# Will this change to a Trainium2 kernel pass its check?

The kernel runs 3 model parts in a row (internlm, longf, tinymoe) on the 8 cores of one Trainium2 chip. It is written with Tile and Bass and kept as a source tree under src/, which a build step joins into one file. The check builds it, runs it in the instruction-level simulator with the race detector on, and compares the outputs with a reference. The source before the change passes.

## The change

~~~diff
--- a/src/internlm/loads.py
+++ b/src/internlm/loads.py
@@ -17,11 +17,11 @@
     yield x[0]
     yield from projection_loads(k, plan, 0, (1, 2))
     yield x[1]
+    yield from projection_loads(k, plan, 1, (1, 2))
     yield from angle_loads(k, plan, 0)
-    yield from projection_loads(k, plan, 1, (1, 2))
+    yield x[2]
     yield from projection_loads(k, plan, 0, (0,))
     yield from projection_loads(k, plan, 1, (0,))
-    yield x[2]
     yield from angle_loads(k, plan, 1)
     yield from x[3:]
 def output_loads(k, plan, core):
--- a/src/internlm/plan.py
+++ b/src/internlm/plan.py
@@ -7,12 +7,11 @@
         a = k.arena
         tiles = range(TILES)
         self.x = [a.sbuf("x", [P, WIDTH], BF16, C + 4096 * i, "load-attn1") for i in tiles]
-        size, at, self.w = STEPS // CHUNKS, C + 20_480, []
-        for c in range(CHUNKS):
-            self.w.append([])
-            for name, width in WEIGHTS:
-                self.w[c].append(a.sbuf(name, [P, size, width], BF16, at, "load-attn1"))
-                at += size * width * 2
+        s, self.w = k.area(C + 20_480, C + 36_864), [[None] * len(WEIGHTS) for _ in range(CHUNKS)]
+        for w in (1, 2, 0):
+            for c in range(CHUNKS):
+                name, width = WEIGHTS[w]
+                self.w[c][w] = s.take(name, [P, STEPS // CHUNKS, width], BF16, "load-attn1" if w else "load-attn2")
         self.xT = Ring(a, "xT", [P, STEPS, P], BF16, A, 2, "attn1")
         s = k.area(GATHERED, D + 36_864)
         self.near_parts = {i: s.take("near_parts", [P, READ], BF16, "load-attn2") for i in tiles if i}
@@ -22,7 +21,7 @@
         self.y_near = {i: s.take("y_near", [P, READ], BF16, "load-attn2") for i in tiles if i}
         self.y_rows = {i: s.take("y_rows", [ROWS, READ], BF16, "attn1-ffn2") for i in tiles if i}
         self.x_rows = s.take("x_rows", [OWN, WIDTH], BF16, "load-crit2")
-        self.first_xT = a.sbuf("first_xT", [P, STEPS, P], BF16, s.at, "attn1")
+        self.first_xT = a.sbuf("first_xT", [P, STEPS, P], BF16, s.at, "attn1-attn2")
         self.y_far = s.take("y_far", [OWN, FAR], BF16, "crit2-moe")
         self.y_first = s.take("y_first", [ROWS, READ], BF16, "crit2-moe")
         self.far = k.nc.dram_tensor("far", [CORES, OWN, FAR], BF16)
--- a/src/score.py
+++ b/src/score.py
@@ -20,6 +20,8 @@
 flip_query = step("flip_query")
 weigh = step("weigh")
 flip_weights = step("flip_weights")
+begin_weights = step("begin_weights")
+end_weights = step("end_weights")
 mix = step("mix")
 near_part = step("near_part")
 near_sum = step("near_sum")
@@ -67,23 +69,24 @@
 load_lower = step("load_lower")
 INTERNLM = (
     spread_gain(), wake(20), scale(0), flip(0), stats(0), load_w_o(), load_biases(), load_rows(), load_lift(1),
-    kv(0, 0), scale(1), flip(1), stats(1), scale(2), kv(0, 1), turn_key(), load_heads(), late_consts(),
-    kv(1, 0), flip(2), kv(1, 1), flip_key(), q(1, 0), stats(2), q(1, 1), scale(3), turn(1), stats(3),
-    kv(2, 0), flip(3), kv(2, 1), flip_heads(1), q(2, 0), weigh(1), q(2, 1), scale(4), turn(2),
-    kv(3, 0), flip_weights(1), kv(3, 1), flip_heads(2), mix(1), q(3, 0), weigh(2), near_part(1), q(3, 1), turn(3), stats(4),
-    flip(4), flip_weights(2), kv(4, 0), flip_heads(3), mix(2), weigh(3), kv(4, 1), near_part(2), near_sum(1), q(4, 0), q(4, 1),
-    flip_weights(3), turn(4), mix(3), q(0, 0), near_part(3), q(0, 1), mark(1), load_lift(0, after=1), load_lower(0),
+    kv(0, 0), scale(1), flip(1), stats(1), kv(0, 1), turn_key(), scale(2), load_heads(),
+    kv(1, 0), kv(1, 1), flip_key(), flip(2), stats(2), q(1, 0), q(1, 1), scale(3), turn(1),
+    kv(2, 0), flip(3), stats(3), kv(2, 1), flip_heads(1), q(2, 0), weigh(1), q(2, 1), scale(4), turn(2), late_consts(),
+    kv(3, 0), flip_weights(1), kv(3, 1), flip_heads(2), mix(1), q(3, 0), weigh(2), q(3, 1), turn(3), near_part(1), stats(4),
+    flip(4), flip_weights(2), kv(4, 0), flip_heads(3), mix(2), weigh(3), kv(4, 1), near_part(2), q(4, 0), q(4, 1),
+    flip_weights(3), turn(4), mix(3), flip_heads(4), near_part(3),
 )
 CROSSING = (
-    turn_query(), near_sum(2), near_consts(), flip_heads(4), flip_query(), weigh(4), flip2(0), project2(0), near_sum(3), flip_heads2(0),
-    flip_weights(4), weigh(0), flip2(1), mix(4), project2(1), near_part(4), flip_heads2(1), flip2(2), project2(2), flip_heads2(2),
+    near_sum(1), near_sum(2), near_sum(3), mark_sent(1), load_lift(0, 0, after=1), near_consts(), flip2(0), project2(0), flip2(1),
+    flip_heads2(0), project2(1), flip_heads2(1), begin_weights(4), flip2(2), project2(2), end_weights(4), flip_heads2(2),
 )
 LONGF = (
-    near_attend(0), near(0), near_attend(1), flip_weights(0), far_part(1), near_attend(2), near_attend(3), mix(0),
-    flip_rows(), weigh2(0), near_sum(4),
-    near(1), far_part(2), near(2), near(3), near(4), near(5), near(6),
-    far_part(3), weigh2(1), flip2(3), project2(3), load_small(),
-    near(7), mark_sent(3), load_lift(2, after=3), flip_heads2(3), far_part(4), far_part(0), load_own(), widen_gain(),
+    near_attend(0), near(0), near_attend(1), flip_weights(4), near_attend(2), mix(4), near_attend(3), mark_sent(2),
+    load_lift(0, 1, after=2), load_lower(0),
+    near_part(4), q(0, 0), q(0, 1), turn_query(), flip_rows(), flip_query(), far_part(1), weigh(0),
+    near(1), near(2), far_part(2), near_sum(4), near(3), near(4), near(5), near(6),
+    flip_weights(0), mix(0), far_part(3), flip2(3), project2(3), load_small(),
+    near(7), mark_sent(3), load_lift(2, after=3), flip_heads2(3), far_part(4), far_part(0), weigh2(0), weigh2(1), load_own(), widen_gain(),
 )
 TINYMOE = (
     flip3(), far_sum(), links(), flip_weights2(0), mix2(0), weigh2(2), flip_weights2(1), lift(0, 0), mix2(1), lift(0, 1),
~~~

## Review

Nothing has been printed yet beyond the change itself, which names begin_weights, end_weights, mark_sent and mark. Where in src/ are these steps defined and with which parameters, given that the change adds begin_weights and end_weights only as step names in src/score.py?

~~~text
$ grep -rnE 'begin_weights|end_weights|mark_sent|def mark|load_lift|late_consts|load_lower|near_consts' src
src/score.py:31:late_consts = step("late_consts")
src/score.py:32:near_consts = step("near_consts")
src/score.py:48:mark_sent = step("mark_sent")
src/score.py:66:load_lift = step("load_lift")
src/score.py:67:load_lower = step("load_lower")
src/score.py:69:    spread_gain(), wake(20), scale(0), flip(0), stats(0), load_w_o(), load_biases(), load_rows(), load_lift(1),
src/score.py:70:    kv(0, 0), scale(1), flip(1), stats(1), scale(2), kv(0, 1), turn_key(), load_heads(), late_consts(),
src/score.py:75:    flip_weights(3), turn(4), mix(3), q(0, 0), near_part(3), q(0, 1), mark(1), load_lift(0, after=1), load_lower(0),
src/score.py:78:    turn_query(), near_sum(2), near_consts(), flip_heads(4), flip_query(), weigh(4), flip2(0), project2(0), near_sum(3), flip_heads2(0),
src/score.py:86:    near(7), mark_sent(3), load_lift(2, after=3), flip_heads2(3), far_part(4), far_part(0), load_own(), widen_gain(),
src/score.py:91:    weigh2(3), mix2(2), lift(0, 2), lift(0, 3), flip_weights2(3), mix2(3), own(0), load_lower(1), load_lift(3),
src/score.py:92:    load_lower(2), lift(1, 0), scales(), send_far(), lift(1, 1), lift(1, 2), factors(), gate(0), lift(1, 3), gate(1),
src/score.py:93:    spread_norm(0), spread_norm(1), lower(0), lift(2, 0), lift(2, 1), own(1), lift(2, 2), lift(2, 3), own(2), mark_sent(6),
src/score.py:94:    load_lift(4, after=6), load_lower(3), load_lower(4), gate(2), lower(1), expert(3), own_lift(0), own_lift(1), own_lift(2),
src/schedule.py:74:            "begin_weights": lambda i: attention1.begin_weights(k, p, i),
src/schedule.py:75:            "end_weights": lambda i: attention1.end_weights(k, p, i),
src/schedule.py:121:            "mark_sent": lambda n: k.marks.pass_by(k.nc.gpsimd, n),
src/schedule.py:123:            "late_consts": lambda: k.consts.late(),
src/schedule.py:126:            "near_consts": lambda: near.constants(k, p),
src/schedule.py:173:            "load_lift": lambda x, *which: self.load(loads3.lift_loads(k, p, x, which or (0, 1))),
src/schedule.py:174:            "load_lower": lambda x: self.load(loads3.lower_loads(k, p, x)),
src/internlm/attention.py:16:def begin_weights(k, plan, i):
src/internlm/attention.py:22:def end_weights(k, plan, i):
src/internlm/attention.py:25:    begin_weights(k, plan, i)
src/internlm/attention.py:26:    end_weights(k, plan, i)
~~~

The grep answered that begin_weights and end_weights are bound at src/schedule.py:74-75 and defined in src/internlm/attention.py, and that load_lift takes a variable list named which at line 173. What do the steps in src/schedule.py from line 1 to 80 do, and how is the after argument handled?

~~~text
$ cat -n src/schedule.py | sed -n '1,80p'
1	from contextlib import ExitStack
2	from src import score
3	from src.common.exchange import exchange
4	from src.common.pe import keep_warm
5	from src.common.program import Program
6	from src.common.types import ENGINE, F32, P
7	from src.internlm import attention as attention1
8	from src.internlm import loads as loads1
9	from src.internlm import output as output1
10	from src.internlm import qkv as qkv1
11	from src.internlm import tokens as tokens1
12	from src.internlm.plan import Plan as Plan1
13	from src.longf import attention as attention2
14	from src.longf import loads as loads2
15	from src.longf import near, own
16	from src.longf import params as params2
17	from src.longf import qkv as qkv2
18	from src.longf import tokens as tokens2
19	from src.longf.plan import Plan as Plan2
20	from src.tinymoe import experts as experts3
21	from src.tinymoe import loads as loads3
22	from src.tinymoe import output as output3
23	from src.tinymoe import tokens as tokens3
24	from src.tinymoe.pipeline import Pipeline
25	from src.tinymoe.plan import Plan as Plan3
26	LATER_SENDS = 8
27	class Schedule:
28	    def __init__(self, k):
29	        self.k = k
30	        self.one, self.two, self.three = Plan1(k), Plan2(k), Plan3(k)
31	        self.links = ExitStack()
32	        self.link = self.mark = None
33	        self.steps = self.internlm() | self.longf() | self.tinymoe()
34	    def connect(self, outs, sends, stream=None, spare=0):
35	        self.links.close()
36	        self.link = self.links.enter_context(exchange(self.k.tc, outs, sends, stream, spare))
37	    def play(self, steps):
38	        for step in steps:
39	            self.mark = step.after
40	            self.steps[step.name](*step.numbers)
41	    def load(self, loads):
42	        self.k.stream.load(loads, self.mark)
43	    def begin(self):
44	        self.load(loads1.first_loads(self.k, self.one))
45	        self.core, self.pool_core = self.k.nc.sync.partition_id(), self.k.nc.gpsimd.partition_id()
46	        one, two = self.one, self.two
47	        arrivals = (*one.near_parts.values(), *one.y_near.values(), *one.far_parts, two.near_mix_all, two.near_parts, two.near_out_rows)
48	        self.connect([t[:] for t in arrivals], len(arrivals), spare=LATER_SENDS)
49	    def internlm(self):
50	        k, p = self.k, self.one
51	        def kv(i, c):
52	            if c == 0:
53	                qkv1.open_bank(k, p, i)
54	            qkv1.project(k, p, i, c, (1, 2), c == 0, (i, c) == (0, 1))
55	        def q(i, c):
56	            if (i, c) == (0, 0):
57	                qkv1.open_bank(k, p, i)
58	            qkv1.project(k, p, i, c, (0,), (i, c) == (0, 0), c == 1)
59	        return {
60	            "load_w_o": lambda: self.load(loads1.output_loads(k, p, self.core)),
61	            "stats": lambda i: tokens1.statistics(k, p, i),
62	            "flip": lambda i: tokens1.flip_tokens(k, p, i),
63	            "spread_gain": lambda: tokens1.spread_gain(k, p),
64	            "scale": lambda i: tokens1.scale_tokens(k, p, i),
65	            "kv": kv,
66	            "q": q,
67	            "turn": lambda i: qkv1.turn_heads(k, p, i),
68	            "turn_key": lambda: qkv1.turn_heads(k, p, 0, qkv1.KEY),
69	            "turn_query": lambda: qkv1.turn_heads(k, p, 0, qkv1.QUERY),
70	            "flip_key": lambda: qkv1.flip_heads(k, p, 0, qkv1.KEY),
71	            "flip_query": lambda: qkv1.flip_heads(k, p, 0, qkv1.QUERY),
72	            "flip_heads": lambda i: qkv1.flip_heads(k, p, i),
73	            "weigh": lambda i: attention1.weigh(k, p, i),
74	            "begin_weights": lambda i: attention1.begin_weights(k, p, i),
75	            "end_weights": lambda i: attention1.end_weights(k, p, i),
76	            "flip_weights": lambda i: attention1.flip_weights(k, p, i),
77	            "mix": lambda i: attention1.mix_values(k, p, i),
78	            "near_part": lambda i: output1.near_part(k, self.link, p, i),
79	            "near_sum": lambda i: output1.near_sum(k, self.link, p, i),
80	            "far_part": lambda i: output1.far_part(k, self.link, p, i),
~~~

Lines 50-58 showed that kv with c 0 and q(0, 0) each call open_bank, and lines 39-42 that the after argument becomes self.mark, passed to k.stream.load. What do the remaining steps from line 81 to 160 call, and which engine passes the marks of mark and mark_sent?

~~~text
$ cat -n src/schedule.py | sed -n '81,160p'
81	            "far_sum": lambda: output1.far_sum(k, p),
82	            "send_far": lambda: output1.send_far(self.link, p),
83	            "store_near": lambda *tiles: output1.store_near(k, p, tiles),
84	            "store_far": lambda: output1.store_far(k, self.link, p),
85	        }
86	    def longf(self):
87	        k, p = self.k, self.two
88	        def last_links():
89	            arrivals = (p.mix_all, p.midT_all, *p.parts, self.three.parts, self.three.y_all)
90	            self.connect([*(t[:] for t in arrivals), self.one.far[:, :, :], self.one.first[:, :, :]], 8, "last")
91	        group = attention2.near_group()
92	        tile = attention2.tile_group
93	        near_steps = (
94	            lambda: near.begin_projection(k, p, self.one),
95	            lambda: near.end_projection(k, p),
96	            lambda: near.norm_mid(k, p),
97	            lambda: near.flip_mid(k, p),
98	            lambda: near.lift(k, p),
99	            lambda: near.begin_lower(k, p),
100	            lambda: near.lower(k, self.link, p),
101	            lambda: near.sum_parts(k, self.link, p),
102	        )
103	        near_attention = (
104	            lambda: attention2.score_heads(k, p, group),
105	            lambda: attention2.soften(k, p, group),
106	            lambda: attention2.flip_weights(k, p, group),
107	            lambda: (attention2.mix_values(k, p, group, p.near_mix[:]), attention2.gather_near(self.link, p)),
108	        )
109	        own_steps = (
110	            lambda: attention2.scatter_own(self.link, p),
111	            lambda: own.project(k, p),
112	            lambda: own.gather_mid(k, self.link, p),
113	            lambda: own.scatter_parts(self.link, p, 0),
114	            lambda: own.scatter_parts(self.link, p, 1),
115	            lambda: own.add(k, p),
116	            lambda: own.finish(k, p),
117	            lambda: own.send(self.link, p),
118	        )
119	        return {
120	            "mark": lambda n: k.marks.pass_by(k.nc.tensor, n),
121	            "mark_sent": lambda n: k.marks.pass_by(k.nc.gpsimd, n),
122	            "hold_sends": lambda n: k.marks.hold_sends(n),
123	            "late_consts": lambda: k.consts.late(),
124	            "wake": lambda n: keep_warm(k.nc, k.flips.take("warm", [P, P], F32)[:], k.consts.ident[:], n),
125	            "warm": lambda n, bank=0: keep_warm(k.nc, k.arena.psum("warm", [P, 512], F32, bank)[:], p.w_o[:, 0, 0:512], 2 * n),
126	            "near_consts": lambda: near.constants(k, p),
127	            "flip_rows": lambda: params2.flip_rows(k, p),
128	            "spread_norm": lambda n: own.spread_norm(k, p, n),
129	            "flip2": lambda j: tokens2.flip_tokens(k, p, self.one, j),
130	            "project2": lambda j: qkv2.project(k, p, j),
131	            "flip_heads2": lambda j: qkv2.flip_heads(k, p, j),
132	            "links": last_links,
133	            "load_heads": lambda: self.load(loads2.head_loads(k, p, self.pool_core)),
134	            "load_biases": lambda: self.load(loads2.bias_loads(k, p, self.core)),
135	            "load_rows": lambda: self.load(loads2.row_loads(k, p)),
136	            "load_own": lambda: loads2.load_own_rows(k, p, self.one),
137	            "weigh2": lambda j: attention2.weigh(k, p, tile(j)),
138	            "flip_weights2": lambda j: attention2.flip_weights(k, p, tile(j)),
139	            "mix2": lambda j: attention2.mix_values(k, p, tile(j), attention2.owned(p, j)),
140	            "near_attend": lambda n: near_attention[n](),
141	            "near": lambda n: near_steps[n](),
142	            "own": lambda n: own_steps[n](),
143	            "own_lift": lambda f: own.lift(k, p, f),
144	            "own_lower": lambda s: own.lower(k, p, s),
145	        }
146	    def tinymoe(self):
147	        k, p = self.k, self.three
148	        sums, hidden = {}, {}
149	        def lift(x, *quarters):
150	            for quarter in quarters or range(4):
151	                experts3.lift(k, p, x, quarter, sums.setdefault(x, []))
152	        def gate(x):
153	            hidden[x] = experts3.gate(k, p, x, sums[x])
154	        pipeline = Pipeline(k.tc)
155	        def step(x):
156	            hidden[x] = pipeline.step(k, p, x, hidden[x - 1], self.sums)
157	        def lower(x):
158	            if x == 0:
159	                self.sums = experts3.output_banks(k)
160	            experts3.lower(k, p, x, hidden[x], self.sums)
~~~

Line 120 showed mark passes on nc.tensor and line 121 showed mark_sent passes on nc.gpsimd. Hazards opened: mark 1 moves from the tensor queue to gpsimd and mark 2 is new; PSUM bank order changes. Where are marks defined, held and passed in src/, and where are stream and banks created?

~~~text
$ grep -rnE 'class Marks|def hold|def pass_by|hold_sends|marks|Stream\(|Banks\(|arena\.psum|a\.psum|\.psum\(' src
src/tinymoe/experts.py:41:    return [k.arena.psum("down3", [TOKENS, BANK_COLUMNS], F32, bank) for bank in (1, 6, 7)][: WIDTH // BANK_COLUMNS]
src/score.py:49:hold_sends = step("hold_sends")
src/schedule.py:120:            "mark": lambda n: k.marks.pass_by(k.nc.tensor, n),
src/schedule.py:121:            "mark_sent": lambda n: k.marks.pass_by(k.nc.gpsimd, n),
src/schedule.py:122:            "hold_sends": lambda n: k.marks.hold_sends(n),
src/schedule.py:125:            "warm": lambda n, bank=0: keep_warm(k.nc, k.arena.psum("warm", [P, 512], F32, bank)[:], p.w_o[:, 0, 0:512], 2 * n),
src/common/arena.py:55:        return self.arena.psum(name, shape, dtype, bank)
src/common/stream.py:11:    def __init__(self, tc, marks, ring=12, soft=3):
src/common/stream.py:12:        self.tc, self.nc, self.marks, self.count = tc, tc.nc, marks, 0
src/common/stream.py:21:                    self.marks.hold(getattr(self.nc, group[0][1].queue), mark)
src/common/order.py:1:class Marks:
src/common/order.py:4:    def pass_by(self, engine, n):
src/common/order.py:7:    def hold(self, queue, n):
src/common/order.py:9:    def hold_sends(self, n):
src/common/program.py:11:        self.marks = Marks(tc)
src/common/program.py:12:        self.stream = Stream(tc, self.marks)
src/common/program.py:13:        self.flips = Banks(self.arena, [0, 1])
src/common/program.py:14:        self.spread = Banks(self.arena, [2, 3, 4, 5])
src/common/program.py:15:        self.pairs = Banks(self.arena, [2, 3])
src/common/program.py:16:        self.wide = Banks(self.arena, [2, 3, 4, 5], width=2)
src/common/program.py:17:        self.turns = Banks(self.arena, [5, 4])
src/common/program.py:18:        self.mixes = Banks(self.arena, [5])
src/common/program.py:19:        self.heads = Banks(self.arena, [6, 7])
src/common/program.py:20:        self.parts = Banks(self.arena, [4, 5])
src/common/program.py:21:        self.far = Banks(self.arena, [6, 7])
src/common/program.py:22:        self.near = Banks(self.arena, [2, 3])
src/common/program.py:23:        self.scores = Banks(self.arena, [4, 5, 0, 1, 4, 5, 4, 5, 4, 5])
src/common/program.py:24:        self.sums = Banks(self.arena, [6, 7])
src/common/program.py:25:        self.lifts = Banks(self.arena, [2, 3, 4, 5])
src/common/program.py:26:        self.lone = Banks(self.arena, [0])
src/common/program.py:27:        self.own = Banks(self.arena, [0, 4, 5])
~~~

The near steps were seen as names only in src/schedule.py lines 93-102. Which tiles does src/longf/near.py write and read in each of them, and in which PSUM banks?

~~~text
$ cat -n src/longf/near.py | sed -n '1,70p'
1	from src.common import rows
2	from src.common.consts import MASKED, keep
3	from src.common.evac import copy
4	from src.common.norms import row_stats, scale_and_shift, standardize
5	from src.common.pe import chain, cut, flip
6	from src.common.types import ALU, BF16, F32, FN, P
7	from src.longf.config import EPS, HALF, HIDDEN_STEPS, NEAR, NEAR_OWN, ROW_DOWN, ROW_O, ROWS, STEPS, WIDTH, WINDOW, WORKERS
8	from src.longf.params import norm_of
9	from src.longf.tokens import rows_of
10	HALVES = (slice(0, HALF), slice(HALF, WIDTH))
11	def constants(k, plan):
12	    nc = k.nc
13	    for n, pick in enumerate(plan.picks):
14	        nc.gpsimd.memset(pick[:], 1.0)
15	        keep(nc, pick[:], -2, ALU.is_equal, n * P - 1, 1, 0.0)
16	    nc.gpsimd.memset(plan.near_mask[:], 0.0)
17	    keep(nc, plan.near_mask[:], 1, ALU.is_ge, WINDOW - 1, -2, MASKED)
18	    keep(nc, plan.near_mask[:], -1, ALU.is_ge, WINDOW + 1, 2, MASKED)
19	    k.consts.spread_owners(plan.near_owners[:])
20	def half_tiles(k, name, count=NEAR):
21	    return [k.near.take(name, [count, HALF], F32) for _ in range(2)]
22	def wide_chain(k, out, pairs, start, stop, halves=(0, 1)):
23	    for h in halves:
24	        chain(k.nc, out[h][:], [(lhsT, rhs[:, HALVES[h]]) for lhsT, rhs in pairs], start=start, stop=stop)
25	def begin_projection(k, plan, before):
26	    out = plan.near_out = half_tiles(k, "near_out")
27	    bias = (k.consts.row(ROW_O, ROWS, NEAR), plan.rows[:])
28	    wide_chain(k, out, [bias, *((pick[:], rows_of(before, n)) for n, pick in enumerate(plan.picks))], True, False)
29	def end_projection(k, plan):
30	    wide_chain(k, plan.near_out, [(plan.near_mix_all[:, r, :], plan.w_o[:, r, :]) for r in range(WORKERS)], False, True)
31	def norm_rows(k, plan, out, sums):
32	    count, halves = out.shape[0], [t[:] for t in sums]
33	    scratch = plan.scratch.take()[:count]
34	    row_stats(k.nc, scratch[:, 12:14], halves, scratch[:, 0:12])
35	    standardize(k.nc, [out[:, half] for half in HALVES], halves, scratch[:, 12:14], EPS, scratch[:, 14:17], k.consts.half[:count, :])
36	def norm_mid(k, plan):
37	    norm_rows(k, plan, plan.near_wide[:], plan.near_out)
38	def flip_mid(k, plan):
39	    for h, engine in enumerate(("act", "dve")):
40	        bank = k.flips.take("flip", [P, STEPS // 2, NEAR], BF16)
41	        flip(k.nc, bank, cut(plan.near_wide[:, HALVES[h]]), k.consts.ident)
42	        for n in range(STEPS // 2):
43	            s = h * STEPS // 2 + n
44	            gain, bias = norm_of(plan, "a", s)
45	            scale_and_shift(k.nc, engine, plan.near_midT[:, s, :], bank[:, n, :], gain, bias)
46	def lift(k, plan):
47	    bank = k.sums.take("near_hidden", [P, HIDDEN_STEPS, NEAR], F32)
48	    ones = k.consts.ident[0:HIDDEN_STEPS, 0:HIDDEN_STEPS].unsqueeze(2).to_broadcast([HIDDEN_STEPS, HIDDEN_STEPS, NEAR])
49	    k.nc.tensor.matmul(bank[:], lhsT=plan.b_up[:], rhs=ones, start=True, stop=False)
50	    for f in range(HIDDEN_STEPS):
51	        pairs = [(plan.w_up[:, s, f * P : (f + 1) * P], plan.near_midT[:, s, :]) for s in range(STEPS)]
52	        chain(k.nc, bank[:, f, :], pairs, start=False, stop=f == HIDDEN_STEPS - 1)
53	    k.nc.scalar.activation(plan.near_hidden[:], bank[:], FN.Gelu_apprx_tanh)
54	def begin_lower(k, plan):
55	    out = plan.near_down = half_tiles(k, "near_down")
56	    wide_chain(k, out, [(k.consts.row(ROW_DOWN, ROWS, NEAR, k.consts.eighth), plan.rows[:])], True, False)
57	    for s in range(STEPS):
58	        h, n = divmod(s, STEPS // 2)
59	        chain(k.nc, out[h][:, n * P : (n + 1) * P], [(plan.near_midT[:, s, :], k.consts.eighth[:])], start=False, stop=False)
60	def lower(k, link, plan):
61	    pairs = [(plan.near_hidden[:, f, :], plan.w_down[:, f, :]) for f in range(HIDDEN_STEPS)]
62	    for h, engine in enumerate(("act", "dve")):
63	        wide_chain(k, plan.near_down, pairs, False, True, [h])
64	        copy(k.nc, engine, plan.near_part[:, HALVES[h]], plan.near_down[h][:])
65	    rows.scatter(link, plan.near_parts[:], plan.near_part[:])
66	def sum_parts(k, link, plan):
67	    out = half_tiles(k, "near_sum", NEAR_OWN)
68	    wide_chain(k, out, [(plan.near_owners[:], plan.near_parts[:])], True, True)
69	    norm_rows(k, plan, plan.near_rows[:], out)
70	    rows.gather(link, plan.near_out_rows[:], plan.near_rows[:])
~~~

The grep showed begin_weights and end_weights at lines 16 and 22 of src/internlm/attention.py. What do they do separately, which PSUM bank holds the scores, and what does flip_weights take?

~~~text
$ cat -n src/internlm/attention.py | sed -n '1,39p'
1	from src.common.evac import copy
2	from src.common.pe import chain, flip
3	from src.common.softmax import exponents, normalize
4	from src.common.types import BF16, F32, P
5	from src.internlm.config import HEAD, QUERIES, SCALE, TILES
6	BANK_TILES = 4
7	def score(k, plan, i, g):
8	    ring = k.pairs if i < BANK_TILES else k.wide
9	    out = ring.take("score", [P, i + 1, P], F32)
10	    query, keys = plan.qkT[:, i, g, :], plan.qkT[:, :, QUERIES, :]
11	    for first in range(0, i + 1, BANK_TILES):
12	        last = min(first + BANK_TILES, i + 1)
13	        k.nc.tensor.matmul(out[:, first:last, :], lhsT=query, rhs=keys[:, first:last, :], start=True, stop=last <= i)
14	    chain(k.nc, out[:, i, :], [(k.consts.ident[:], k.consts.upto[:])], start=False)
15	    return out
16	def begin_weights(k, plan, i):
17	    scores = [score(k, plan, i, g)[:].rearrange("t j r -> t (j r)") for g in range(QUERIES)]
18	    tiles = plan.weighted[i] = [plan.weights.take() for _ in range(QUERIES)]
19	    flat = [t[:].rearrange("t j r -> t (j r)")[:, : (i + 1) * P] for t in tiles]
20	    plan.scored[i] = flat, plan.small.take()[:]
21	    exponents(k.nc, flat, scores, SCALE, plan.scored[i][1])
22	def end_weights(k, plan, i):
23	    normalize(k.nc, *plan.scored[i])
24	def weigh(k, plan, i):
25	    begin_weights(k, plan, i)
26	    end_weights(k, plan, i)
27	def flip_weights(k, plan, i):
28	    count = i + 1
29	    turned = plan.weightsT.take()
30	    for g, engine in enumerate(("dve", "act")):
31	        bank = k.turns.take("turn", [P, count, P], BF16)
32	        flip(k.nc, bank, [plan.weighted[i][g][:, j, :] for j in range(count)], k.consts.ident)
33	        copy(k.nc, engine, turned[:, :count, g, :], bank[:])
34	    plan.weighted[i] = turned
35	def mix_values(k, plan, i):
36	    out = k.mixes.take("mix", [HEAD, QUERIES, P], F32)
37	    chain(k.nc, out[:], [(plan.v[:, j, :], plan.weighted[i][:, j]) for j in range(i + 1)])
38	    plan.mixed[i] = plan.mix.take()
39	    copy(k.nc, "act", plan.mixed[i][:], out[:])
~~~

Open are the sends' order and counts, the marks on gpsimd and PSUM banks. The sends' steps call a link that src/schedule.py line 36 opens with exchange. How does src/common/exchange.py share semaphores and order among sends and arrivals, given that near_part(3), the near sums and near_attend(3) change order?

~~~text
$ cat -n src/common/exchange.py | sed -n '1,25p'
1	from contextlib import contextmanager
2	from src.common import first
3	from src.common.types import CHIP
4	class Exchange:
5	    def __init__(self, tc, handle, spare):
6	        self.tc, self.handle, self.used = tc, handle, spare
7	    def _send(self, out, src, **pattern):
8	        sem = self.handle.sems[self.used]
9	        self.used += 1
10	        got = self.handle.remote_dma_broadcast_einops(out, src, remote_sem=sem, **pattern)
11	        self.handle.wait_inc(sem, got, acquire=[out])
12	    def to_first(self, wholes, pairs):
13	        sem = self.handle.sems[self.used]
14	        self.used += 1
15	        return sem, first.send(self.tc, self.handle, sem, pairs), wholes
16	    def collect(self, received, store, *queues):
17	        first.collect(self.tc, self.handle, received, store, *queues)
18	    def gather(self, out, src, pattern, **sizes):
19	        self._send(out, src, repeat=pattern, sizes=sizes)
20	    def scatter(self, out, src, pattern, **sizes):
21	        self._send(out, src, rearrange=pattern, sizes=sizes)
22	@contextmanager
23	def exchange(tc, outs, sends, stream=None, spare=0):
24	    with tc.collective(replica_groups=CHIP, shared_outs=outs, sems=sends + spare, stream=stream) as handle:
25	        yield Exchange(tc, handle, spare)
~~~

Found on src/schedule.py 94-96, near.py 21-37, attention.py 8-9 and program.py 15 and 22: near(0) holds near_out in banks 2 and 3 until near(2), while weigh(0), now between near(0) and near(1), takes scores in the same banks. Docs on Tile are not yet seen. Which pages and lines describe release of a tile, the reuse of a slot, and reads of a stale tile?

~~~text
$ grep -rnE 'release|offset=|stale|deadlock|program order' docs
(library or docs, not printed)
~~~

The grep pointed to docs/trainium-docs/programming-models/02-tile.md lines 48-65 on hand-placed tiles and line 246 on releases. What does Tile do when a tile is written between two uses of an older tile on the same bytes?

~~~text
$ cat -n docs/trainium-docs/programming-models/02-tile.md | sed -n '46,68p'
(library or docs, not printed)
~~~

Page 02-tile.md line 48 said that, for tiles placed with offset=, Tile holds the first write to a tile until older tiles sharing its bytes are past their last use. Whether Tile's scheduler may reorder near(1) ahead of weigh(0) is open. Do lines 178 to 191 of src/schedule.py play all steps in the score's order?

~~~text
$ cat -n src/schedule.py | sed -n '176,191p'
176	            "flip3": lambda: tokens3.flip_tokens(k, p, self.two),
177	            "scales": lambda: tokens3.scales(k, p),
178	            "factors": lambda: tokens3.factors(k, p),
179	            "lift": lift,
180	            "gate": gate,
181	            "lower": lower,
182	            "expert": step,
183	            "finish": lambda n: last_steps[n](),
184	        }
185	def run(tc, ins, outs, stack):
186	    with tc.manual_schedule():
187	        s = Schedule(Program(tc, ins, outs, stack))
188	        s.begin()
189	        for steps in (score.INTERNLM, score.CROSSING, score.LONGF, score.TINYMOE):
190	            s.play(steps)
191	        s.links.close()
~~~

Whether manual_schedule keeps each engine's instructions as written decides if near(1) could overtake weigh(0) on the tensor engine. What do the Tile pages say of manual_schedule?

~~~text
$ grep -rnE manual_schedule docs/trainium-docs/programming-models
(library or docs, not printed)
~~~

Page 02-tile.md line 184 said that inside a manual_schedule region without engines= each engine issues in written order, and lines 185-190 of src/schedule.py play every step inside such a region, so near(1) cannot overtake weigh(0). Banks 2 and 3 thus close a cycle of waits. Does the check of the changed kernel report that deadlock?

## Verdict

1. The change moves q(0), turn_query, flip_query and weigh(0) from INTERNLM and CROSSING into LONGF. Weigh(0) now stands between near(0) and near(1).
2. near(0) is begin_projection (src/longf/near.py 25-28): it takes two near_out tiles from k.near, banks 2 and 3 (program.py 22), and writes them with stop False. near(1) adds to them (line 30); norm_mid, near(2), reads them (line 37).
3. weigh(0) calls score, which for i = 0 takes k.pairs (attention.py 8-9), also banks 2 and 3 (program.py 15), once per query head.
4. Before, weigh(0) ran in CROSSING, ahead of near(0). Now its first score matmul must wait for near_out's last use at near(2), by Tile's rule for tiles on shared bytes.
5. Near(2) needs near(1)'s matmuls, written later. Line 186 of src/schedule.py puts all steps under manual_schedule, which keeps written order, so the tensor engine cannot reach them: a cycle.
6. Each send takes its own semaphore (exchange.py 8-9).
7. The placement of w_q against the longf tiles was not worked through, so it stays open. Marks 1 and 2 on gpsimd, and the load counts, stay open with less weight.
8. The PSUM cycle weighs most: the build likely reports a deadlock.

Forecast: deadlock.

## The check

~~~text
tile_stack_internlm_longf_tinymoe.py: 40 modules, 1521 lines
E   concourse.bass_interp.DeadlockException: Deadlock detected!
E   Tile score_265_1285 (needed by I-1286, InstMatmult from src/internlm/attention.py:13) is waiting for a slot of tag 'score_265' (without tag= or offset=, a tile's tag is its name) of pool 'banks' (bufs=1); live tiles on the bytes of that tag's free slots: near_out_237_1133.
E   If tiles on the same bytes must be live at the same time, give one of them other bytes, for example with offset= or a larger ring window.
Core 0 deadlocked waiting for tile slot score_265_1285 (space=PSUM, bytes=262144, tag=Some("score_265_banks_100")) in I-1286
(cores stuck: [0]; every core's waits and its program are in check.log)
1 failed
~~~

## Finding the cause

The message confirms the wait: score_265 of weigh(0) waits for near_out_237, a tile from the ring of banks 2 and 3. A cure must also leave no second fault, so: what does check.log list as held, parked or waiting besides score_265_1285?

~~~text
$ grep -rnE 'waiting|live tiles|near_out_237|score_26|Deadlock' check.log
2:Core 0, ins I-1287, InstMatmult from src/common/pe.py:6 deadlocked waiting for instruction I-1286, InstMatmult from src/internlm/attention.py:13 to start in instruction I-1287
3:Core 0, ins I-1289, InstMatmult from src/internlm/attention.py:13 deadlocked waiting for instruction I-1287, InstMatmult from src/common/pe.py:6 to start in instruction I-1289
4:Core 0, ins I-1290, InstMatmult from src/common/pe.py:6 deadlocked waiting for instruction I-1289, InstMatmult from src/internlm/attention.py:13 to start in instruction I-1290
5:Core 0, ins I-1294, InstTensorReduce from src/common/softmax.py:5 deadlocked waiting for instruction I-1286, InstMatmult from src/internlm/attention.py:13 to complete in instruction I-1294
6:Core 0, ins I-1294, InstTensorReduce from src/common/softmax.py:5 deadlocked waiting for instruction I-1287, InstMatmult from src/common/pe.py:6 to complete in instruction I-1294
7:Core 0, ins I-1295, InstTensorScalarPtr from src/common/softmax.py:6 deadlocked waiting for instruction I-1294, InstTensorReduce from src/common/softmax.py:5 to complete in instruction I-1295
8:Core 0, ins I-1296, InstActivation from src/common/softmax.py:7 deadlocked waiting for instruction I-1295, InstTensorScalarPtr from src/common/softmax.py:6 to complete in instruction I-1296
9:Core 0, ins I-1296, InstActivation from src/common/softmax.py:7 deadlocked waiting for instruction I-1286, InstMatmult from src/internlm/attention.py:13 to complete in instruction I-1296
10:Core 0, ins I-1296, InstActivation from src/common/softmax.py:7 deadlocked waiting for instruction I-1294, InstTensorReduce from src/common/softmax.py:5 to complete in instruction I-1296
11:Core 0, ins I-1297, InstTensorReduce from src/common/softmax.py:5 deadlocked waiting for instruction I-1290, InstMatmult from src/common/pe.py:6 to complete in instruction I-1297
12:Core 0, ins I-1297, InstTensorReduce from src/common/softmax.py:5 deadlocked waiting for instruction I-1289, InstMatmult from src/internlm/attention.py:13 to complete in instruction I-1297
13:Core 0, ins I-1297, InstTensorReduce from src/common/softmax.py:5 deadlocked waiting for instruction I-1295, InstTensorScalarPtr from src/common/softmax.py:6 to start in instruction I-1297
14:Core 0, ins I-1298, InstTensorScalarPtr from src/common/softmax.py:6 deadlocked waiting for instruction I-1297, InstTensorReduce from src/common/softmax.py:5 to complete in instruction I-1298
15:Core 0, ins I-1299, InstActivation from src/common/softmax.py:7 deadlocked waiting for instruction I-1297, InstTensorReduce from src/common/softmax.py:5 to complete in instruction I-1299
16:Core 0, ins I-1299, InstActivation from src/common/softmax.py:7 deadlocked waiting for instruction I-1298, InstTensorScalarPtr from src/common/softmax.py:6 to complete in instruction I-1299
[cut]
~~~

The change also moves late_consts behind weigh(1), which adds the upto mask: which constants do the early and late parts of src/common/consts.py set?

~~~text
$ cat -n src/common/consts.py | sed -n '1,40p'
1	from src.common.types import ALU, BF16, CORES, F32, FREE, P
2	MASKED = -(2.0**100)
3	ROWS = P // CORES
4	PAD = 4 * ROWS
5	def keep(nc, tile, columns, compare, base, step, fill):
6	    nc.gpsimd.affine_select(
7	        out=tile, in_=tile, pattern=[[columns, tile.shape[-1]]], compare_op=compare, fill=fill, base=base, channel_multiplier=step
8	    )
9	class Consts:
10	    def __init__(self, nc, area):
11	        self.nc = nc
12	        self.ident = area.take("ident", [P, P], BF16, "load-out")
13	        self.one = area.take("one", [P, 1], BF16, "load-out")
14	        self.upto = area.take("upto", [P, P], BF16, "load-out")
15	        self.since = area.take("since", [P, P], BF16, "load-out")
16	        self.half = area.take("half", [P, 1], F32, "load-out")
17	        self.eighth = area.take("eighth", [P, P], BF16, "load-out")
18	        self.owned = area.take("owned", [P, PAD + ROWS + PAD], BF16, "load-out")
19	        nc.gpsimd.memset(self.ident[:], 1.0)
20	        keep(nc, self.ident[:], -1, ALU.is_equal, 0, 1, 0.0)
21	        nc.gpsimd.memset(self.upto[:], 0.0)
22	        keep(nc, self.upto[:], -1, ALU.is_ge, 0, 1, MASKED)
23	        nc.gpsimd.memset(self.half[:], -0.5)
24	        nc.gpsimd.memset(self.eighth[:], 1.0 / CORES)
25	        keep(nc, self.eighth[:], -1, ALU.is_equal, 0, 1, 0.0)
26	    def late(self):
27	        self.nc.gpsimd.memset(self.one[:], 1.0)
28	        self.nc.gpsimd.memset(self.owned[:], 0.0)
29	        self.spread_owners(self.owned[:, PAD : PAD + ROWS])
30	        self.nc.gpsimd.memset(self.since[:], 0.0)
31	        keep(self.nc, self.since[:], 1, ALU.is_ge, 0, -1, MASKED)
32	    def spread_owners(self, out):
33	        rows = out.shape[-1]
34	        blocks = self.ident[: CORES * rows, : CORES * rows].rearrange("p (r t) -> p t r", t=rows)
35	        self.nc.vector.reduce_max(out, blocks, axis=FREE)
36	    def owners(self, tile=0, tiles=1):
37	        first = PAD - ROWS * tile
38	        return self.owned[:, first : first + ROWS * tiles]
39	    def row(self, which, rows, width, matrix=None):
40	        return (matrix or self.ident)[0:rows, which : which + 1].to_broadcast([rows, width])
~~~

A cure by placing weigh(0) elsewhere needs the users of banks 2 and 3. Which lines in src/ take tiles from spread, pairs, wide, near, lifts and the other bank rings?

~~~text
$ grep -rnE 'k\.(flips|spread|pairs|wide|turns|mixes|heads|parts|far|near|scores|sums|lifts|lone|own)\b' src
src/tinymoe/tokens.py:10:        bank, mine = k.flips.take("flip", [P, SOURCE_STEPS // 2, TOKENS], BF16), range(b, SOURCE_STEPS, 2)
src/tinymoe/tokens.py:21:    total = k.sums.take("squares", [TOKENS, 1], F32)
src/tinymoe/tokens.py:32:    root = k.sums.take("root", [P, TOKENS], F32)
src/tinymoe/tokens.py:35:    factor = k.sums.take("factor", [P, EXPERTS, TOKENS], F32)
src/tinymoe/experts.py:5:    return [k.lifts.take("lift", [P, HIDDEN_STEPS, TOKENS], F32) for _ in range(count)]
src/schedule.py:124:            "wake": lambda n: keep_warm(k.nc, k.flips.take("warm", [P, P], F32)[:], k.consts.ident[:], n),
src/internlm/tokens.py:10:        columns, bank = slice(n * size, (n + 1) * size), k.spread.take("gain", [P, size], F32)
src/internlm/tokens.py:24:        bank = k.flips.take("flip", [P, HALF, P], BF16)
src/internlm/output.py:22:        share(k, k.parts, plan, i, columns, part[:, columns], engine)
src/internlm/output.py:26:        sums(k, k.flips, plan, [i], columns, [plan.near_parts[i][:, columns]], plan.y_rows[i][:, columns], engine)
src/internlm/output.py:34:        share(k, k.parts, plan, i, columns, out, ("act", "dve")[n % 2])
src/internlm/output.py:41:        sums(k, k.far, plan, tiles, columns, landings, out, ("act", "dve")[n % 2])
src/internlm/output.py:43:        sums(k, k.far, plan, [0], columns, [plan.far_parts[0][:, columns]], plan.y_first[:, columns], engine)
src/internlm/attention.py:8:    ring = k.pairs if i < BANK_TILES else k.wide
src/internlm/attention.py:31:        bank = k.turns.take("turn", [P, count, P], BF16)
src/internlm/attention.py:36:    out = k.mixes.take("mix", [HEAD, QUERIES, P], F32)
src/internlm/qkv.py:11:    plan.projected[i] = k.heads.take("qkv", [P, QKV], F32)
src/internlm/qkv.py:40:    bank = k.flips.take("flip", [P, len(heads), P], BF16)
src/longf/params.py:8:    bank = k.flips.take("flip", [P, BLOCKS, 8], BF16)
src/longf/tokens.py:9:    bank = k.flips.take("flip", [P, STEPS, P], BF16)
src/longf/near.py:21:    return [k.near.take(name, [count, HALF], F32) for _ in range(2)]
src/longf/near.py:40:        bank = k.flips.take("flip", [P, STEPS // 2, NEAR], BF16)
src/longf/near.py:47:    bank = k.sums.take("near_hidden", [P, HIDDEN_STEPS, NEAR], F32)
src/longf/own.py:10:    out = k.lone.take("out2", [P, HALF], F32)
src/longf/own.py:19:    bank = k.lone.take("flip", [P, BLOCKS, P], BF16)
src/longf/own.py:28:    out = k.sums.take("spread", [P, HALF], F32)
src/longf/own.py:34:    bank = k.own.take("hidden2", [P, TOKENS], F32)
src/longf/own.py:38:    bank = k.own.take("down2", [P, TOKENS], F32)
src/longf/own.py:53:    bank = k.lone.take("rows", [P, BLOCKS, P], F32)
src/longf/attention.py:23:    out = k.scores.take("score2", [group.count, width], F32)
src/longf/attention.py:44:        bank = k.flips.take("flip", [P, len(group.keys), group.count], BF16)
src/longf/attention.py:51:    sums = k.sums.take("mix2", [P, group.count], F32)
src/longf/qkv.py:7:    out = k.sums.take("qkv2", [P, QKV], F32)
src/longf/qkv.py:12:    bank = k.flips.take("flip", [P, 2, P], BF16)
~~~

No print has shown the sizes in src/longf/config.py. What are NEAR, NEAR_TILES, NEAR_OWN, HIDDEN_STEPS and TOKENS, which place the longf tiles beside w_q?

~~~text
$ grep -rnE . src/longf/config.py
1:TOKENS = 512
2:WIDTH = 768
3:TILES = TOKENS // 128
4:HEAD = 64
5:HEADS = 2
6:WORKERS = 6
7:STEPS = WIDTH // 128
8:QKV = 3 * HEADS * HEAD
9:HIDDEN = 3072
10:HIDDEN_STEPS = HIDDEN // 8 // 128
11:OWN = TOKENS // 8
12:ROWS_A_TILE = OWN // TILES
13:HALF = WIDTH // 2
14:SCALE = 0.125
15:EPS = 1e-5
16:WINDOW = 128
17:FIRST_TILE = 1
18:NEAR = 96
19:NEAR_TILES = 3
20:NEAR_OWN = NEAR // 8
21:NORMS = ("g_a", "b_a", "g_m", "b_m")
22:ROW_QKV, ROW_O, ROW_DOWN, ROW_NORMS = 0, 1, 2, 3
23:ROWS = ROW_NORMS + len(NORMS)
~~~

What order of steps do lines 77 to 98 of src/score.py hold after the change?

~~~text
$ cat -n src/score.py | sed -n '70,100p'
70	INTERNLM = (
71	    spread_gain(), wake(20), scale(0), flip(0), stats(0), load_w_o(), load_biases(), load_rows(), load_lift(1),
72	    kv(0, 0), scale(1), flip(1), stats(1), kv(0, 1), turn_key(), scale(2), load_heads(),
73	    kv(1, 0), kv(1, 1), flip_key(), flip(2), stats(2), q(1, 0), q(1, 1), scale(3), turn(1),
74	    kv(2, 0), flip(3), stats(3), kv(2, 1), flip_heads(1), q(2, 0), weigh(1), q(2, 1), scale(4), turn(2), late_consts(),
75	    kv(3, 0), flip_weights(1), kv(3, 1), flip_heads(2), mix(1), q(3, 0), weigh(2), q(3, 1), turn(3), near_part(1), stats(4),
76	    flip(4), flip_weights(2), kv(4, 0), flip_heads(3), mix(2), weigh(3), kv(4, 1), near_part(2), q(4, 0), q(4, 1),
77	    flip_weights(3), turn(4), mix(3), flip_heads(4), near_part(3),
78	)
79	CROSSING = (
80	    near_sum(1), near_sum(2), near_sum(3), mark_sent(1), load_lift(0, 0, after=1), near_consts(), flip2(0), project2(0), flip2(1),
81	    flip_heads2(0), project2(1), flip_heads2(1), begin_weights(4), flip2(2), project2(2), end_weights(4), flip_heads2(2),
82	)
83	LONGF = (
84	    near_attend(0), near(0), near_attend(1), flip_weights(4), near_attend(2), mix(4), near_attend(3), mark_sent(2),
85	    load_lift(0, 1, after=2), load_lower(0),
86	    near_part(4), q(0, 0), q(0, 1), turn_query(), flip_rows(), flip_query(), far_part(1), weigh(0),
87	    near(1), near(2), far_part(2), near_sum(4), near(3), near(4), near(5), near(6),
88	    flip_weights(0), mix(0), far_part(3), flip2(3), project2(3), load_small(),
89	    near(7), mark_sent(3), load_lift(2, after=3), flip_heads2(3), far_part(4), far_part(0), weigh2(0), weigh2(1), load_own(), widen_gain(),
90	)
91	TINYMOE = (
92	    flip3(), far_sum(), links(), flip_weights2(0), mix2(0), weigh2(2), flip_weights2(1), lift(0, 0), mix2(1), lift(0, 1),
93	    flip_weights2(2),
94	    weigh2(3), mix2(2), lift(0, 2), lift(0, 3), flip_weights2(3), mix2(3), own(0), load_lower(1), load_lift(3),
95	    load_lower(2), lift(1, 0), scales(), send_far(), lift(1, 1), lift(1, 2), factors(), gate(0), lift(1, 3), gate(1),
96	    spread_norm(0), spread_norm(1), lower(0), lift(2, 0), lift(2, 1), own(1), lift(2, 2), lift(2, 3), own(2), mark_sent(6),
97	    load_lift(4, after=6), load_lower(3), load_lower(4), gate(2), lower(1), expert(3), own_lift(0), own_lift(1), own_lift(2),
98	    own_lower(0), own_lower(1), own_lower(2), own(3), own_lower(3), own_lower(4), own_lower(5), own(4),
99	    store_near(1, 2, 3, 4), store_far(), expert(4), own(5), lower(4), finish(0), own(6), own(7), finish(1), finish(2),
100	)
~~~

Of src/common/program.py, lines 11 to 27 were seen in a grep. What is CONSTANTS_END, and what does the rest of the file set?

~~~text
$ cat -n src/common/program.py | sed -n '1,29p'
1	from src.common.arena import END, SMALL, Area, Arena, Banks
2	from src.common.consts import Consts
3	from src.common.order import Marks
4	from src.common.stream import Stream
5	CONSTANTS_END = SMALL + 1376
6	class Program:
7	    def __init__(self, tc, ins, outs, stack):
8	        self.tc, self.nc, self.ins, self.outs = tc, tc.nc, ins, outs
9	        self.arena = Arena(tc, stack)
10	        self.consts = Consts(self.nc, Area(self.arena, SMALL, CONSTANTS_END))
11	        self.marks = Marks(tc)
12	        self.stream = Stream(tc, self.marks)
13	        self.flips = Banks(self.arena, [0, 1])
14	        self.spread = Banks(self.arena, [2, 3, 4, 5])
15	        self.pairs = Banks(self.arena, [2, 3])
16	        self.wide = Banks(self.arena, [2, 3, 4, 5], width=2)
17	        self.turns = Banks(self.arena, [5, 4])
18	        self.mixes = Banks(self.arena, [5])
19	        self.heads = Banks(self.arena, [6, 7])
20	        self.parts = Banks(self.arena, [4, 5])
21	        self.far = Banks(self.arena, [6, 7])
22	        self.near = Banks(self.arena, [2, 3])
23	        self.scores = Banks(self.arena, [4, 5, 0, 1, 4, 5, 4, 5, 4, 5])
24	        self.sums = Banks(self.arena, [6, 7])
25	        self.lifts = Banks(self.arena, [2, 3, 4, 5])
26	        self.lone = Banks(self.arena, [0])
27	        self.own = Banks(self.arena, [0, 4, 5])
28	    def area(self, start=CONSTANTS_END, end=END):
29	        return Area(self.arena, start, end)
~~~

The message and check.log agree: the first score matmul of weigh(0), I-1286, is stuck on near_out, and the grep showed near.py 21 taking k.near tiles. Does weigh(0) behind near(2) let the kernel build and match?

The message names score_265, a PSUM tile needed by I-1286, the matmul at src/internlm/attention.py:13, and near_out_237, alive on its bytes. near(0) takes two near_out tiles from k.near, banks 2 and 3 (program.py 22), opens their sums (near.py 25-28), and norm_mid in near(2) reads them last. weigh(0) takes its scores from k.pairs, also banks 2 and 3 (program.py 15). In src/score.py the change put weigh(0) at line 86, behind near(0) at line 84 and ahead of near(1) and near(2) at line 87. Manual schedule keeps the written order on the tensor engine, so the matmuls of near(1) stand behind the score matmul, which waits for near_out's release. Before, weigh(0) stood in CROSSING, ahead of near(0).

~~~diff
--- a/src/score.py
+++ b/src/score.py
@@ -83,8 +83,8 @@
 LONGF = (
     near_attend(0), near(0), near_attend(1), flip_weights(4), near_attend(2), mix(4), near_attend(3), mark_sent(2),
     load_lift(0, 1, after=2), load_lower(0),
-    near_part(4), q(0, 0), q(0, 1), turn_query(), flip_rows(), flip_query(), far_part(1), weigh(0),
-    near(1), near(2), far_part(2), near_sum(4), near(3), near(4), near(5), near(6),
+    near_part(4), q(0, 0), q(0, 1), turn_query(), flip_rows(), flip_query(), far_part(1),
+    near(1), near(2), weigh(0), far_part(2), near_sum(4), near(3), near(4), near(5), near(6),
     flip_weights(0), mix(0), far_part(3), flip2(3), project2(3), load_small(),
     near(7), mark_sent(3), load_lift(2, after=3), flip_heads2(3), far_part(4), far_part(0), weigh2(0), weigh2(1), load_own(), widen_gain(),
 )
~~~

The kernel likely builds and passes: near_out is released at near(2), the scores of weigh(0) are read before near(5) takes banks 2 and 3 again, and flip_weights(0) still follows weigh(0). The remaining risk is a second fault hidden behind the build's stop, such as a mark or load order.

~~~text
tile_stack_internlm_longf_tinymoe.py: 40 modules, 1521 lines
Relative error of output 0 in the simulator: 3.788e-03
Relative error of output 1 in the simulator: 7.064e-03
Relative error of output 2 in the simulator: 8.037e-03
1 passed
~~~

## Why

In the changed src/score.py, weigh(0) stood between near(0) and near(1). near(0) begins sums in two near_out tiles from k.near, PSUM banks 2 and 3; near(1) ends those sums and near(2) reads them. weigh(0) takes its score tiles from k.pairs, also banks 2 and 3. src/schedule.py plays all steps inside manual_schedule() without engines=, where, by 02-tile.md, every engine issues in written order; so the matmuls of near(1) stood behind the score matmul. The build stopped with score_265 waiting and near_out_237 live on its bytes. Moving only weigh(0), to directly after near(2), made the check pass, which bears this out. In these runs, weigh(0) between near(0) and near(1) deadlocked the build, while weigh(0) ahead of near(0), as before the change, or directly after near(2) passed.

Read before the verdict: src/schedule.py:1-80, src/schedule.py:81-160, src/longf/near.py:1-70, src/internlm/attention.py:1-39, src/common/exchange.py:1-25, docs/trainium-docs/programming-models/02-tile.md:46-68, src/schedule.py:176-191.
